# Will this change to a Trainium2 kernel pass its check?

The kernel runs 3 model parts in a row (unet, rnnt, qwen05) on the 8 cores of one Trainium2 chip. It is written with Tile and Bass and kept as a source tree under src/, which a build step joins into one file. The check builds it, runs it in the instruction-level simulator with the race detector on, and compares the outputs with a reference. The source before the change passes.

## The change

~~~diff
--- a/src/common/exchange.py
+++ b/src/common/exchange.py
@@ -1,31 +1,32 @@
 from contextlib import contextmanager
 GROUPS = [list(range(8))]
-RING = 8
+RING, LANES = 3, 13
 class Exchange:
     def __init__(self, k):
-        self.k, self.used, self.sent = k, 0, []
+        self.k, self.rounds = k, []
     @contextmanager
-    def open(self, outs, moves):
-        with self.k.tc.collective(replica_groups=GROUPS, shared_outs=[t[:] for t in outs], sems=RING + moves) as self.cc:
+    def open(self, outs):
+        with self.k.tc.collective(replica_groups=GROUPS, shared_outs=[t[:] for t in outs], sems=RING + LANES) as self.cc:
             yield
-            for i in range(max(0, len(self.sent) - RING), len(self.sent)):
+            for i in range(max(0, len(self.rounds) - RING), len(self.rounds)):
                 self.read(i)
-        assert self.used == moves, self.used
     def read(self, i):
-        self.cc.wait_inc(self.cc.sems[i % RING], self.k.nc.gpsimd.remote_dma_broadcast_local_sem_inc, acquire_for_writing=[self.sent[i]], block_collective=True)
-    def send(self, dst, src, sem, pattern):
-        if len(self.sent) >= RING:
-            self.read(len(self.sent) - RING)
-        local = self.cc.sems[len(self.sent) % RING]
-        self.sent.append(src)
-        return self.cc.remote_dma_broadcast_einops(dst, src, remote_sem=sem, local_sem=local, **pattern)
-    def gather(self, out, in_, pattern, hold=False):
-        self.move([(out, in_)], hold, repeat=pattern)
-    def scatter(self, out, in_, pattern):
-        self.move([(out, in_)], rearrange=pattern)
-    def move(self, moves, hold=False, **pattern):
-        sem = self.cc.sems[RING + self.used]
-        self.used += 1
-        count = sum(self.send(dst, src, sem, pattern) for dst, src in moves)
-        self.cc.wait_inc(sem, count, acquire=[dst for dst, _ in moves], block_collective=hold)
+        sources = self.rounds[i]
+        count = self.k.nc.gpsimd.remote_dma_broadcast_local_sem_inc * len(sources)
+        self.cc.wait_inc(self.cc.sems[i % RING], count, acquire_for_writing=sources, block_collective=True)
+    def gather(self, moves, pattern, hold=False):
+        self.round(moves, hold, repeat=pattern)
+    def scatter(self, moves, pattern):
+        self.round(moves, rearrange=pattern)
+    def round(self, moves, hold=False, **pattern):
+        n, lanes = len(self.rounds), {}
+        if n >= RING:
+            self.read(n - RING)
+        self.rounds.append([src for _, _, src in moves])
+        for lane, dst, src in moves:
+            sem, into = self.cc.sems[RING + lane], lanes.setdefault(lane, [0, []])
+            into[0] += self.cc.remote_dma_broadcast_einops(dst, src, remote_sem=sem, local_sem=self.cc.sems[n % RING], **pattern)
+            into[1].append(dst)
+        for lane, (count, dsts) in lanes.items():
+            self.cc.wait_inc(self.cc.sems[RING + lane], count, acquire=dsts, block_collective=hold)
 
--- a/src/qwen05/config.py
+++ b/src/qwen05/config.py
@@ -11,5 +11,6 @@
 EPS = 1e-6
 FILL = 20
 STEP_FILL = 2
+ROW, MIX, PART, LANES = 0, 2, 3, 6
 MASKED = -(2.0**100)
 
--- a/src/qwen05/down.py
+++ b/src/qwen05/down.py
@@ -9,5 +9,5 @@
             terms = ((h.hid[0:n, m, i * 128 : i * 128 + 128], w.down[0:n, m, cols]) for m, (_, n) in enumerate(cf.HT))
             line.wait(s.pe, s.pe.up(matmul.accumulate(k, ps[:, b, 0 : cf.WIDE], terms, gate=b == 0)))
             line.up(copy(h.part[i][:, cols], ps[:, b, 0 : cf.WIDE]))
-    k.x.scatter(h.parts[i][:], h.part[i][:], "R (S s) c -> S (R s) c")
+    k.x.scatter([(h.lane + cf.PART + i, h.parts[i][:], h.part[i][:])], "R (S s) c -> S (R s) c")
 
--- a/src/qwen05/finish.py
+++ b/src/qwen05/finish.py
@@ -1,3 +1,4 @@
+from src.qwen05 import config as cf
 def run(k, h):
-    k.x.gather(h.slots[:], h.h[:], "R t c -> S t R c")
+    k.x.gather([(h.lane + cf.ROW, h.slots[:], h.h[:])], "R t c -> S t R c")
 
--- a/src/qwen05/heads.py
+++ b/src/qwen05/heads.py
@@ -21,5 +21,5 @@
             s.finished(s.dve, done[3 - 2 * t], h.mix[t])
     if other.pool:
         norm.send(k, other.h)
-    k.x.move([(h.mixes[16 * t : 16 * t + 16, :, :], h.mix[t][:]) for t in (1, 0)], rearrange="R (S s) d -> S s R d")
+    k.x.scatter([(h.lane + cf.MIX, h.mixes[16 * t : 16 * t + 16, :, :], h.mix[t][:]) for t in (1, 0)], "R (S s) d -> S s R d")
 
--- a/src/qwen05/norm.py
+++ b/src/qwen05/norm.py
@@ -42,8 +42,7 @@
     pool = {"pool": other.pool} if other.pool else {}
     return order.section(k, pe=pe, act=act, dve=[*dve, *other.dve], **pool)
 def send(k, h):
-    for i, out in enumerate(h.hrows):
-        k.x.gather(out[:], h.h[16 * i : 16 * i + 16, :], "R s c -> S (R s) c")
+    k.x.gather([(h.lane + cf.ROW + i, out[:], h.h[16 * i : 16 * i + 16, :]) for i, out in enumerate(h.hrows)], "R s c -> S (R s) c")
 def first(k, p, h, sums):
     alone, at = Beside(k, p, h, 0), cf.ROWS * h.g
     with order.section(k, dve=[*alone.dve, sums], pool=alone.pool) as s:
--- a/src/qwen05/plan.py
+++ b/src/qwen05/plan.py
@@ -10,7 +10,7 @@
         self.down = put(f"q{i}_wd", [128, 5, cf.C], BF16)
 class Half:
     def __init__(self, put, first, shared, slots, g):
-        self.g, self.tiles = g, (2 * g, 2 * g + 1)
+        self.g, self.tiles, self.lane = g, (2 * g, 2 * g + 1), cf.LANES * g
         name = lambda n: f"q{'ab'[g]}_{n}"
         self.x, self.h = put(name("x"), [2 * cf.ROWS, cf.WIDE], F32), put(name("h"), [cf.ROWS, cf.C], BF16)
         self.sq, self.norm = put(name("sq"), [2 * cf.ROWS, cf.WIDE], BF16), put(name("norm"), [2 * cf.ROWS, 8], F32)
--- a/src/rnnt/config.py
+++ b/src/rnnt/config.py
@@ -9,6 +9,7 @@
 BANKS = ((3, 4, 5), (6, 7, 0))
 UP = 10
 EPS = 1e-5
+LANE = 12
 FILL = 8
 VECTORS = (("b_in", 20), ("b_mup", 10), ("g_m", 5), ("b_m", 5))
 
--- a/src/rnnt/down.py
+++ b/src/rnnt/down.py
@@ -29,5 +29,5 @@
 def send(k, p):
     with order.section(k, dve=[p.yrows, p.yout]) as s:
         s.dve.up(k.nc.vector.tensor_copy(p.yout[:], p.yrows[:]))
-    k.x.gather(p.slots[:], p.yout[:], "R t c -> S t R c")
+    k.x.gather([(cf.LANE, p.slots[:], p.yout[:])], "R t c -> S t R c")
 
--- a/src/schedule.py
+++ b/src/schedule.py
@@ -9,7 +9,6 @@
 from src.unet import layer as unet_layer
 from src.unet import load as unet_load
 from src.unet import plan as unet_plan
-MOVES = 49
 def run(tc, ins, outs):
     k = Kernel(tc, ins, outs)
     u, r, q = unet_plan.Plan(k), rnnt_plan.Plan(k), qwen_plan.Plan(k)
@@ -42,7 +41,7 @@
             send(qwen_load.down(k, w[0], 0) + qwen_load.projections(k, w[1], 1))
         elif i == 0 and stage == "down a":
             send(qwen_load.up(k, w[1], 1) + qwen_load.down(k, w[1], 1))
-    with tc.manual_schedule(), k.x.open(u.shared + r.shared + q.shared, MOVES):
+    with tc.manual_schedule(), k.x.open(u.shared + r.shared + q.shared):
         send(unet_load.first(k, u))
         k.table("Silu")
         unet_layer.run(k, u, in_unet)
--- a/src/unet/config.py
+++ b/src/unet/config.py
@@ -7,5 +7,6 @@
 LAST = 512
 MINE = 96
 FILL = (4, 4, 3, 2)
+RESID, MIX, ROWS = 10, 5, 3
 GAINS = ("g_r1", "b_r1", "b_c1c", "time", "g_r2", "b_r2", "b_c2c", "g_at", "b_at", "b_o")
 
--- a/src/unet/heads.py
+++ b/src/unet/heads.py
@@ -26,5 +26,5 @@
         counts = attend.run(k, s, items(p), p.p, p.pt, p.soft, None, beside)
         for t in range(6):
             s.finished(s.dve, counts[t], p.mix[t])
-    k.x.move([(p.mixes[16 * t : 16 * t + 16, :, :], p.mix[t][:]) for t in range(6)], rearrange="R (S s) d -> S s R d")
+    k.x.scatter([(cf.MIX, p.mixes[16 * t : 16 * t + 16, :, :], p.mix[t][:]) for t in range(6)], "R (S s) d -> S s R d")
 
--- a/src/unet/leave.py
+++ b/src/unet/leave.py
@@ -21,5 +21,5 @@
         s.dve.wait(s.pe, s.pe.up(turn.blocks(k, banks(1), [p.y[:, m, :] for m in range(5)], 128)))
         s.dve.up(nc.vector.tensor_copy(p.yrows[:], turn.view(banks(1), n, cf.C)))
 def send(k, p):
-    k.x.gather(p.slots[:], p.yrows[:], "R t c -> S t R c", hold=True)
+    k.x.gather([(cf.ROWS, p.slots[:], p.yrows[:])], "R t c -> S t R c", hold=True)
 
--- a/src/unet/norms.py
+++ b/src/unet/norms.py
@@ -11,8 +11,8 @@
 def banks(pair):
     return [pair[0:80, b, 0 : cf.HALF] for b in range(2)]
 def send(k, p, n):
-    for t, out in enumerate(p.every[n % 2]):
-        k.x.gather(out[:], p.h[n % 2][t :: cf.KT, :], "R p t -> S (R p) t")
+    x = n % 2
+    k.x.gather([(cf.KT * x + t, out[:], p.h[x][t :: cf.KT, :]) for t, out in enumerate(p.every[x])], "R p t -> S (R p) t")
     fill.run(k, k.arena.pairs[2], p.zeros, cf.FILL[n])
 def open_section(k, p, source, turned=()):
     small = [*p.norm, k.arena.pairs[3], k.c.groups, k.c.centers]
@@ -44,5 +44,5 @@
             out=p.res[:].rearrange("c r (n s) -> c n r s", s=16), in_=p.x[:].rearrange("c (n r s) -> c n r s", n=6, s=16),
             func=ACTF.Identity, bias=p.col["b_o"], scale=1.0))
     send(k, p, 2)
-    k.x.scatter(p.resid_d[:, :], p.res[:], "R c S t -> S (R c) t")
+    k.x.scatter([(cf.RESID, p.resid_d[:, :], p.res[:])], "R c S t -> S (R c) t")
 
~~~

## Review

The diff replaces one arrival semaphore per move by 13 lanes, most of them shared by several rounds, and shortens the ring of local semaphores from 8 sends to 3 rounds. The first question, from the calls in its hunks, is which lines of src/ issue or defer rounds, in which modules, and where KT, the number of norm lanes per parity, is set.

~~~text
$ grep -rnE 'k\.x\.|\.send\(|send\(|KT\b.*=|hrows|\.every|cf\.ROWS\b.*=|^ROWS|\.run\(k, h\)|finish' src
src/qwen05/down.py:12:    k.x.scatter(h.parts[i][:], h.part[i][:], "R (S s) c -> S (R s) c")
src/qwen05/norm.py:29:            s.finished(s.dve, done, h.h)
src/qwen05/norm.py:44:def send(k, h):
src/qwen05/norm.py:45:    for i, out in enumerate(h.hrows):
src/qwen05/norm.py:46:        k.x.gather(out[:], h.h[16 * i : 16 * i + 16, :], "R s c -> S (R s) c")
src/qwen05/norm.py:55:    send(k, h)
src/qwen05/config.py:3:KT = 7
src/qwen05/config.py:5:ROWS = 32
src/qwen05/layer.py:3:from src.qwen05 import finish
src/qwen05/layer.py:41:            finish.run(k, a)
src/qwen05/layer.py:47:    finish.run(k, b)
src/qwen05/project.py:14:        pe += [*h.hrows, k.c.ident, *columns.pairs(k)]
src/qwen05/project.py:21:            s.act.wait(s.pe, s.pe.up(matmul.accumulate(k, ps, ((wt[:, t, :], h.ht[:, t, :]) for t in range(cf.KT)), gate=j == 0)))
src/qwen05/plan.py:17:        self.hrows = [first(name(f"hrows{t}"), [128, cf.C], BF16) for t in range(2)]
src/qwen05/plan.py:31:        self.shared = [*self.hrows, self.mixes, *self.parts, self.slots]
src/qwen05/mixed.py:17:        norm.send(k, h)
src/qwen05/columns.py:12:            line.wait(s.pe, s.pe.up(turn.blocks(k, pair[:, b, :], [h.hrows[i][:, t * 128 : t * 128 + 128] for t in range(lo, hi)], 128)))
src/qwen05/columns.py:19:    with order.section(k, pe=[*h.hrows, k.c.ident, *pairs(k)], act=both, dve=both) as s:
src/qwen05/fold.py:20:        norm.send(k, h)
src/qwen05/up.py:13:        pe += [*h.hrows, k.c.ident, *columns.pairs(k)]
src/qwen05/finish.py:2:    k.x.gather(h.slots[:], h.h[:], "R t c -> S t R c")
src/qwen05/heads.py:21:            s.finished(s.dve, done[3 - 2 * t], h.mix[t])
src/qwen05/heads.py:23:        norm.send(k, other.h)
src/qwen05/heads.py:24:    k.x.move([(h.mixes[16 * t : 16 * t + 16, :, :], h.mix[t][:]) for t in (1, 0)], rearrange="R (S s) d -> S s R d")
src/schedule.py:20:            send(unet_load.second(k, u) + rnnt_load.w_in(k, r, 0, 2))
src/schedule.py:23:            send(unet_load.third(k, u))
src/schedule.py:25:            send(rnnt_load.w_in(k, r, 2, 5) + unet_load.fourth(k, u) + rnnt_load.first(k, r) + rnnt_load.second(k, r) + rnnt_load.third(k, r))
src/schedule.py:28:            send(qwen_load.vectors(k, q))
src/schedule.py:30:            send(rnnt_load.fourth(k, r) + qwen_load.projections(k, w[0], 0) + qwen_load.mixed(k, w[0], 0))
src/schedule.py:35:            rnnt_layer.send(k, r)
src/schedule.py:37:            send(qwen_load.up(k, w[0], 0))
src/schedule.py:39:            send(qwen_load.mixed(k, w[1], 1))
src/schedule.py:42:            send(qwen_load.down(k, w[0], 0) + qwen_load.projections(k, w[1], 1))
src/schedule.py:44:            send(qwen_load.up(k, w[1], 1) + qwen_load.down(k, w[1], 1))
src/schedule.py:45:    with tc.manual_schedule(), k.x.open(u.shared + r.shared + q.shared, MOVES):
src/schedule.py:46:        send(unet_load.first(k, u))
src/common/stream.py:17:    def send(self, groups):
src/common/order.py:20:    def finished(self, line, n, *tensors):
src/common/exchange.py:16:    def send(self, dst, src, sem, pattern):
src/common/exchange.py:29:        count = sum(self.send(dst, src, sem, pattern) for dst, src in moves)
(70 lines in all)
~~~

The list was cut at 40 of 70 lines: it shows qwen05 sends in down.py, norm.py, heads.py, mixed.py, fold.py and finish.py, but neither a unet sender nor unet's KT. The open block of the diff begins at src/schedule.py:45. This read asks in which order the unet, rnnt and qwen05 rounds are issued, which decides which rounds lie between two uses of a lane.

~~~text
$ cat -n src/schedule.py | sed -n '1,70p'
1	from src.common.kernel import Kernel
2	from src.qwen05 import layer as qwen_layer
3	from src.qwen05 import load as qwen_load
4	from src.qwen05 import plan as qwen_plan
5	from src.qwen05 import tables as qwen_tables
6	from src.rnnt import layer as rnnt_layer
7	from src.rnnt import load as rnnt_load
8	from src.rnnt import plan as rnnt_plan
9	from src.unet import layer as unet_layer
10	from src.unet import load as unet_load
11	from src.unet import plan as unet_plan
12	MOVES = 49
13	def run(tc, ins, outs):
14	    k = Kernel(tc, ins, outs)
15	    u, r, q = unet_plan.Plan(k), rnnt_plan.Plan(k), qwen_plan.Plan(k)
16	    w = [qwen_plan.Weights(k, i) for i in range(2)]
17	    send = k.stream.send
18	    def in_unet(stage):
19	        if stage == "conv1":
20	            send(unet_load.second(k, u) + rnnt_load.w_in(k, r, 0, 2))
21	            qwen_tables.fixed(k, q)
22	        elif stage == "conv2":
23	            send(unet_load.third(k, u))
24	        elif stage == "heads":
25	            send(rnnt_load.w_in(k, r, 2, 5) + unet_load.fourth(k, u) + rnnt_load.first(k, r) + rnnt_load.second(k, r) + rnnt_load.third(k, r))
26	    def in_rnnt(stage):
27	        if stage == "drive":
28	            send(qwen_load.vectors(k, q))
29	        elif stage == "steps":
30	            send(rnnt_load.fourth(k, r) + qwen_load.projections(k, w[0], 0) + qwen_load.mixed(k, w[0], 0))
31	    def in_qwen(i, stage):
32	        if stage == "start":
33	            qwen_tables.loaded(k, q, r.w_in)
34	        elif i == 0 and stage == "columns":
35	            rnnt_layer.send(k, r)
36	        elif i == 0 and stage == "project a":
37	            send(qwen_load.up(k, w[0], 0))
38	        elif i == 1 and stage == "project a":
39	            send(qwen_load.mixed(k, w[1], 1))
40	        elif i == 0 and stage == "up a":
41	            k.store(1, r.slots, range(4))
42	            send(qwen_load.down(k, w[0], 0) + qwen_load.projections(k, w[1], 1))
43	        elif i == 0 and stage == "down a":
44	            send(qwen_load.up(k, w[1], 1) + qwen_load.down(k, w[1], 1))
45	    with tc.manual_schedule(), k.x.open(u.shared + r.shared + q.shared, MOVES):
46	        send(unet_load.first(k, u))
47	        k.table("Silu")
48	        unet_layer.run(k, u, in_unet)
49	        k.table("Sigmoid")
50	        rnnt_layer.steps(k, r, u.y, u.yrows, in_rnnt)
51	        k.table("Exp")
52	        k.store(0, u.slots, range(6))
53	        rnnt_layer.mlp(k, r, q.halves)
54	        qwen_layer.run(k, q, w, r.sums, in_qwen)
55	        for h in q.halves:
56	            k.store(2, h.slots, h.tiles)
~~~

Lines 48 to 54 of schedule.py run unet, then the rnnt steps, then rnnt mlp, then qwen05, and line 35 sends rnnt's round at qwen05 stage "columns" of layer 0. qwen05/layer.py is imported at line 2. This read asks in which order the two halves' ROW, MIX and PART rounds are issued over the two layers and into finish.

~~~text
$ cat -n src/qwen05/layer.py | sed -n '1,50p'
1	from src.qwen05 import columns
2	from src.qwen05 import down
3	from src.qwen05 import finish
4	from src.qwen05 import fold
5	from src.qwen05 import heads
6	from src.qwen05 import mixed
7	from src.qwen05 import norm
8	from src.qwen05 import project
9	from src.qwen05 import up
10	FIRST, LAST = slice(0, 3), slice(3, 5)
11	def run(k, p, weights, sums, during):
12	    a, b = p.halves
13	    for h in (a, b):
14	        norm.first(k, p, h, sums)
15	    during(0, "start")
16	    for i, w in enumerate(weights):
17	        if i == 0:
18	            columns.run(k, a)
19	            during(i, "columns")
20	        project.run(k, p, a, w, turned=i == 0)
21	        during(i, "project a")
22	        if i == 0:
23	            columns.run(k, b)
24	        else:
25	            fold.run(k, p, b, 2 * i)
26	        heads.run(k, p, a, w)
27	        project.run(k, p, b, w, turned=i == 0)
28	        mixed.run(k, a, w)
29	        heads.run(k, p, b, w, norm.Beside(k, p, a, 2 * i + 1))
30	        k.table("Silu")
31	        up.run(k, p, a, w, FIRST)
32	        during(i, "up a")
33	        mixed.run(k, b, w, norm.Beside(k, p, b, 2 * i + 1))
34	        up.run(k, p, a, w, LAST)
35	        down.run(k, a, w, 0)
36	        during(i, "down a")
37	        down.run(k, a, w, 1)
38	        up.run(k, p, b, w, FIRST)
39	        fold.run(k, p, a, 2 if i == 0 else None)
40	        if i:
41	            finish.run(k, a)
42	        up.run(k, p, b, w, LAST)
43	        k.table("Exp")
44	        for t in range(2):
45	            down.run(k, b, w, t)
46	    fold.run(k, p, b)
47	    finish.run(k, b)
~~~

Line 48 of schedule.py calls unet_layer.run, imported at line 9 from src/unet/layer.py. Unet's lanes are KT times parity plus t for the norm rounds, 5 for the heads, 10 for the residue and 3 for the leave. This read asks in which order unet's norm rounds, heads, residue and leave are issued.

~~~text
$ cat -n src/unet/layer.py | sed -n '1,40p'
1	from src.common import fill
2	from src.unet import config as cf
3	from src.unet import conv
4	from src.unet import enter
5	from src.unet import heads
6	from src.unet import leave
7	from src.unet import norms
8	def run(k, p, during):
9	    pairs = k.arena.pairs
10	    enter.run(k, p)
11	    norms.first(k, p)
12	    conv.run(k, p.w1, p.every[0], pairs[0])
13	    during("conv1")
14	    norms.second(k, p, pairs[0])
15	    conv.run(k, p.w2, p.every[1], pairs[1])
16	    during("conv2")
17	    norms.third(k, p, pairs[1])
18	    k.table("Exp")
19	    heads.run(k, p)
20	    during("heads")
21	    leave.residual(k, p)
22	    fill.run(k, pairs[2], p.zeros, cf.FILL[3])
23	    leave.run(k, p)
24	    leave.send(k, p)
~~~

Unet issues norm rounds 0, 1, 2, the residue, heads and leave (layer.py:11-24); qwen05 issues a, b, then MIX, ROW and PART rounds in turn (layer.py:13-47). Hazards named: a lane's old wait met by a later round's increments, a reused local semaphore, sources overwritten before read(), gpsimd blocking. How does lib define wait_inc, from the diff, and what does block_collective choose?

~~~text
$ grep -rnE 'def wait_inc|block_collective|acquire_for_writing|remote_dma_broadcast_local_sem_inc|def remote_dma_broadcast_einops|def collective' lib/concourse
(library or docs, not printed)
~~~

The grep found wait_inc at lib/concourse/tile.py lines 727 to 806, with its contract from about line 607, and a rule on waits in open_sends.py near line 656. This read asks what a wait without block_collective does and which engine carries it.

~~~text
$ cat -n lib/concourse/tile.py | sed -n '600,679p'
(library or docs, not printed)
~~~

The grep pointed to lib/concourse/tile.py:727-806 as the body of wait_inc. This read asks which instructions it holds when block_collective is false, as for the diff's lane waits without hold.

~~~text
$ cat -n lib/concourse/tile.py | sed -n '727,806p'
(library or docs, not printed)
~~~

Tile.py:727-806 states that wait_inc on one of a block's own semaphores (not a kept one), without block_collective, executes nothing itself; on this core, later accesses to the buffers named in acquire= are held until what it announces has come in, as are some other instructions that its docstring lists. Unet's leave uses lane 3 (hold), PART a reuses it, and k.store(0, u.slots) reads in between. Which queue carries stores and loads, and where are unet's KT and its readers of resid_d, mixes and every?

~~~text
$ grep -rnE 'def store|dma_start|self\.queue|resid_d|\bp\.mixes|p\.slots|h\.slots|u\.slots|h\.parts|h\.mixes|^KT|self\.every|every\[|mixed\b.*\[|self\.shared|in (enumerate|zip)\(tensors' src
src/qwen05/down.py:12:    k.x.scatter(h.parts[i][:], h.part[i][:], "R (S s) c -> S (R s) c")
src/qwen05/config.py:3:KT = 7
src/qwen05/plan.py:31:        self.shared = [*self.hrows, self.mixes, *self.parts, self.slots]
src/qwen05/plan.py:51:        self.shared = [t for h in self.halves for t in h.shared]
src/qwen05/mixed.py:6:    pe = [h.mixes, h.mixt, w.o, k.c.ident, turned, pair]
src/qwen05/mixed.py:8:        s.dve.wait(s.pe, s.pe.up(turn.blocks(k, bank, [h.mixes[:, r, :] for r in range(cf.HEADS)], n)))
src/qwen05/fold.py:8:    with order.section(k, pe=[p.fold, *h.parts, pair], dve=[pair, h.x, *then.dve] + [h.h] * last, **act) as s:
src/qwen05/fold.py:12:                mm = nc.tensor.matmul(ps[rows, :], lhsT=p.fold[:, i, :], rhs=h.parts[i][:, b * cf.WIDE : (b + 1) * cf.WIDE], start=i == 0, stop=i == 1)
src/qwen05/finish.py:2:    k.x.gather(h.slots[:], h.h[:], "R t c -> S t R c")
src/qwen05/heads.py:24:    k.x.move([(h.mixes[16 * t : 16 * t + 16, :, :], h.mix[t][:]) for t in (1, 0)], rearrange="R (S s) d -> S s R d")
src/schedule.py:30:            send(rnnt_load.fourth(k, r) + qwen_load.projections(k, w[0], 0) + qwen_load.mixed(k, w[0], 0))
src/schedule.py:39:            send(qwen_load.mixed(k, w[1], 1))
src/schedule.py:52:        k.store(0, u.slots, range(6))
src/schedule.py:56:            k.store(2, h.slots, h.tiles)
src/common/stream.py:11:        self.tc, self.queue = k.tc, k.nc.sync
src/common/stream.py:21:                self.queue.wait_ge(self.gate, self.opened)
src/common/stream.py:26:                    self.queue.wait_ge(sem, counts[sem])
src/common/stream.py:28:                    self.queue.dma_start(out=load.out, in_=load.source).then_inc(sem, 16)
src/common/attend.py:17:    scored, peaks, exps, turned, copied, inverse, mixed, done = ([None] * total for _ in range(8))
src/common/attend.py:59:            mixed[n] = s.pe.up(matmul.accumulate(k, ps, ((pt[n % 2][:, r * rows : r * rows + rows], v) for r, v in enumerate(it.values))))
src/common/attend.py:60:            s.dve.wait(s.pe, mixed[n])
src/common/kernel.py:19:    def store(self, out, slots, blocks):
src/common/kernel.py:22:            self.nc.sync.dma_start(out=rows[n], in_=slots[i * 16 : i * 16 + 16, :, :])
src/rnnt/down.py:32:    k.x.gather(p.slots[:], p.yout[:], "R t c -> S t R c")
src/rnnt/config.py:3:KT = 5
src/rnnt/plan.py:29:        self.shared = [self.slots]
src/unet/config.py:4:KT = 5
src/unet/layer.py:12:    conv.run(k, p.w1, p.every[0], pairs[0])
src/unet/layer.py:15:    conv.run(k, p.w2, p.every[1], pairs[1])
src/unet/project.py:10:        src = every[t][:].rearrange("p (n r s) -> p n r s", r=8, s=16)[:, :, bass.ds(pid, 1), :]
src/unet/project.py:13:    pairs, every = k.arena.pairs, p.every[0]
src/unet/project.py:18:    nc, v, pairs, every = k.nc, k.nc.vector, k.arena.pairs, p.every[0]
src/unet/project.py:27:                mm = nc.tensor.matmul(pair[:, b, 0 : cf.HALF], lhsT=w[:, t, :], rhs=every[t][:, b * cf.HALF : (b + 1) * cf.HALF], start=t == 0, stop=t == cf.KT - 1)
src/unet/project.py:43:            mm = matmul.accumulate(k, ps[:, r * 192 : r * 192 + 192], ((every[t][:, at : at + 128], p.wv[:, t, :]) for t in range(cf.KT)))
src/unet/plan.py:23:        self.every = [[place(f"u_every{n}{t}", [128, 768], BF16) for t in range(5)] for n, place in enumerate(gathers)]
src/unet/plan.py:37:        self.resid_d = k.nc.dram_tensor("u_resid_d", [640, 96], F32)
src/unet/plan.py:40:        self.shared = [*self.every[0], *self.every[1], self.resid_d, self.mixes, self.slots]
src/unet/leave.py:6:    k.nc.sync.dma_start(out=p.resid[:], in_=p.resid_d[:, :].rearrange("(k p) t -> p k t", p=128))
src/unet/leave.py:9:    pe, n = [p.mixes, p.last, p.mixt, p.wo, p.y, k.c.ident, *pairs[:2]], cf.MINE
src/unet/leave.py:11:        pairs_of_heads = [p.mixes[:, 2 * r : 2 * r + 2, :].rearrange("t r d -> t (r d)") for r in range(4)]
(44 lines in all)
~~~

Answered: stores and stream loads share nc.sync (kernel.py:22, stream.py:28); unet KT is 5; leave.py:6 reads resid_d by sync, leave.py:9 mixes by PE, project.py:27 every[0] by PE matmul. Open: project.py:10's engine, and whether store(0) on sync waits on lane 3 itself when PART a increments it. How does lib say readers follow an executing wait, and what flags reused semaphores?

~~~text
$ grep -rnE 'def remote_wait_inc|data_deps_only|[Ss]emaphore race|different increments|could (also )?be met|SemaphoreRace|satisfied by' lib/concourse
(library or docs, not printed)
~~~

The grep pointed to SemaphoreRace in race_detector.pyi:42 and remote_wait_inc in bass.py:848 and bass_core_rust.pyi:350, without printing what they require. project.py:10's engine is still unread. How do the docs describe the race rule for a reused semaphore, and the way a reader on another queue, such as the sync store of u.slots, waits for arrivals on a lane?

~~~text
$ grep -rnE 'block_collective|wait_inc|[Ss]emaphore.{0,60}(race|reus)|(race|reus).{0,60}semaphore|unordered.{0,40}inc|increment.{0,60}(order|race)' docs
(library or docs, not printed)
~~~

The docs grep pointed to 02-tile.md:120, on what the engines of a critical section without done= wait for by default at entry. The detector's rule and the store's own wait were not shown. Sections in norm.py, heads.py and down.py come from order. Does order.section in src/common/order.py keep that default, or order each engine only by the tensors it names?

~~~text
$ cat -n src/common/order.py | sed -n '1,70p'
1	from contextlib import contextmanager
2	class Line:
3	    def __init__(self, tc, engine, name):
4	        self.engine, self.sem, self.n = engine, tc.alloc_semaphore(name), 0
5	    def up(self, inst):
6	        inst.then_inc(self.sem, 1)
7	        self.n += 1
8	        return self.n
9	    def wait(self, other, n):
10	        if n > 0:
11	            self.engine.wait_ge(other.sem, n)
12	    def own(self):
13	        self.wait(self, self.n)
14	class Lines:
15	    def __init__(self, tc):
16	        nc = tc.nc
17	        self.pe, self.act, self.dve = Line(tc, nc.tensor, "pe"), Line(tc, nc.scalar, "act"), Line(tc, nc.vector, "dve")
18	        self.pool = Line(tc, nc.gpsimd, "pool")
19	        self.early = []
20	    def finished(self, line, n, *tensors):
21	        self.early.append((line, n, tensors))
22	@contextmanager
23	def section(k, **uses):
24	    done, lines = {}, k.lines
25	    lines.early = []
26	    for name in uses:
27	        getattr(lines, name).n = 0
28	    with k.tc.tile_critical(done=done):
29	        yield lines
30	        for line, n, tensors in [(getattr(lines, e), getattr(lines, e).n, t) for e, t in uses.items()] + lines.early:
31	            done.setdefault((line.sem, n), []).extend(t[:] for t in tensors)
~~~

Order.py:28 opens tile_critical with done=, so the default entry waits of 02-tile.md:120, which are stated for a section without done=, are not shown for these sections. stream.py:11-28 issues gated loads on nc.sync: does it open its critical section with done= too, and can sync lag behind the next increments?

~~~text
$ cat -n src/common/stream.py | sed -n '1,50p'
1	from typing import NamedTuple
2	RING = 4
3	class Load(NamedTuple):
4	    tensor: object
5	    out: object
6	    source: object
7	def whole(tensor, source):
8	    return Load(tensor, tensor[:], source)
9	class Stream:
10	    def __init__(self, k):
11	        self.tc, self.queue = k.tc, k.nc.sync
12	        self.ring = [k.tc.alloc_semaphore(f"load{i}") for i in range(RING)]
13	        self.gate, self.opened, self.turn = k.tc.alloc_semaphore("gate"), 0, 0
14	    def open(self, inst):
15	        inst.then_inc(self.gate, 1)
16	        self.opened += 1
17	    def send(self, groups):
18	        done, counts = {}, {}
19	        with self.tc.tile_critical(done=done):
20	            if self.opened:
21	                self.queue.wait_ge(self.gate, self.opened)
22	            for group in groups:
23	                sem = self.ring[self.turn % RING]
24	                self.turn += 1
25	                if counts.get(sem):
26	                    self.queue.wait_ge(sem, counts[sem])
27	                for load in group:
28	                    self.queue.dma_start(out=load.out, in_=load.source).then_inc(sem, 16)
29	                counts[sem] = counts.get(sem, 0) + 16 * len(group)
30	                done[(sem, counts[sem])] = [t[:] for t in {load.tensor.name: load.tensor for load in group}.values()]
~~~

Stream.py:19 opens tile_critical with done= too; whether sync waits on lanes there, or lags, was not shown. Still unread: project.py:10's engine, the detector's rule, rnnt/down.py's import of cf and unet's placement. The question for the check is whether an intermediate round always separates two uses of a lane.

## Verdict

1. Rounds now share lanes out of 13 arrival semaphores and take three local semaphores in turn; before, each move had its own arrival semaphore, and the sends took eight local ones in turn.
2. Lane waits without hold execute nothing themselves (tile.py:727-806), so the order of reuse is looked for in the data; leave's wait, with hold, executes on Pool. Unet (layer.py:11-24, KT 5): norms take lanes 0-4, 5-9, 0-4; residue 10, heads 5, leave 3. conv2 lies between rounds sharing 5, the second norm round between uses of 0-4, heads between uses of 3.
3. Leave holds Pool, so each core's first qwen05 round follows it; PART a reuses lane 3 after that. leave.py:6 reads lane 10's data long before PART b.
4. In qwen05/layer.py:13-47 MIX separates ROW rounds, PART separates ROW from fold or finish, and ROW separates MIX and PART uses. Old arrivals therefore precede new ones.
5. Sync may wait late (kernel.py:22), and that weighs most: the old count is complete before new increments start, so likely no different increments meet it. The detector's rule was not read: open.
6. read(n - 3) executes on Pool for the full round before its local semaphore is reused; local completion needs no later round, so no cycle was found.
7. Sources: h[0] was already rewritten before the old reads of moves 2-4, likely ordered by arrivals. Memory placement, project.py:10 and the import of cf in rnnt/down.py stay open. It likely passes.

Forecast: passes.

## The check

~~~text
tile_stack_unet_rnnt_qwen05.py: 50 modules, 1386 lines
Relative error of output 0 in the simulator: 2.676e-03
Relative error of output 1 in the simulator: 3.648e-03
Relative error of output 2 in the simulator: 4.124e-03
1 passed
~~~

## What the pass rests on

The changed kernel passed, with relative errors of 2.676e-03, 3.648e-03 and 4.124e-03; a pass does not show why. Step 2 of the verdict put weight on lanes 0-4 and 5-9 alternating between consecutive norm rounds. This read of src/unet/norms.py asks what exact line sets the lane by parity, and which sections stand between the first and second norm rounds.

~~~text
$ cat -n src/unet/norms.py | sed -n '1,48p'
1	from concourse import mybir
2	from src.common import columns
3	from src.common import fill
4	from src.common import groupnorm
5	from src.common import order
6	from src.common import turn
7	from src.unet import config as cf
8	ALU, ACTF = mybir.AluOpType, mybir.ActivationFunctionType
9	def halves(t):
10	    return [t[:, 0 : cf.HALF], t[:, cf.HALF : cf.T]]
11	def banks(pair):
12	    return [pair[0:80, b, 0 : cf.HALF] for b in range(2)]
13	def send(k, p, n):
14	    x = n % 2
15	    k.x.gather([(cf.KT * x + t, out[:], p.h[x][t :: cf.KT, :]) for t, out in enumerate(p.every[x])], "R p t -> S (R p) t")
16	    fill.run(k, k.arena.pairs[2], p.zeros, cf.FILL[n])
17	def open_section(k, p, source, turned=()):
18	    small = [*p.norm, k.arena.pairs[3], k.c.groups, k.c.centers]
19	    return order.section(k, pe=[*small, *turned], dve=[*small, *source], pool=[p.w, k.c.neg_half], act=[p.w, *source])
20	def first(k, p):
21	    pair = k.arena.pairs[0]
22	    ps = turn.view(pair[:, 0, :], 80, cf.T)
23	    with open_section(k, p, [pair, p.pend], [p.rows, k.c.ident]) as s:
24	        groupnorm.stats(k, s, halves(ps), p)
25	        s.dve.wait(s.dve, columns.to_columns(k, s, p.cols[:], p.rows[:], 7))
26	        s.dve.up(k.nc.vector.tensor_add(p.pend[:], p.col["b_c1c"], p.col["time"]))
27	        groupnorm.run(k, s, halves(ps), p.h[0], halves(p.h[0]), p, p.col["g_r1"], p.col["b_r1"], ACTF.Silu, 7)
28	    send(k, p, 0)
29	    with order.section(k, dve=[pair, p.x]) as s:
30	        s.dve.up(k.nc.vector.tensor_copy(p.x[:], ps))
31	def second(k, p, pair):
32	    with open_section(k, p, [pair, p.pend]) as s:
33	        groupnorm.stats(k, s, banks(pair), p)
34	        groupnorm.run(k, s, banks(pair), p.h[1], halves(p.h[1]), p, p.col["g_r2"], p.col["b_r2"], ACTF.Silu, 7, pending=p.pend[:])
35	    send(k, p, 1)
36	def third(k, p, pair):
37	    with open_section(k, p, [p.x, pair, p.res]) as s:
38	        for part, conv in zip(halves(p.x), banks(pair)):
39	            s.dve.up(k.nc.vector.scalar_tensor_tensor(out=part, in0=conv, scalar=p.col["b_c2c"], in1=part, op0=ALU.add, op1=ALU.add))
40	        s.dve.own()
41	        groupnorm.stats(k, s, halves(p.x), p)
42	        groupnorm.run(k, s, halves(p.x), p.h[0], halves(p.h[0]), p, p.col["g_at"], p.col["b_at"], ACTF.Identity, 7)
43	        s.act.up(k.nc.scalar.activation(
44	            out=p.res[:].rearrange("c r (n s) -> c n r s", s=16), in_=p.x[:].rearrange("c (n r s) -> c n r s", n=6, s=16),
45	            func=ACTF.Identity, bias=p.col["b_o"], scale=1.0))
46	    send(k, p, 2)
47	    k.x.scatter([(cf.RESID, p.resid_d[:, :], p.res[:])], "R c S t -> S (R c) t")
~~~

The lib grep had pointed to SemaphoreRace in lib/concourse/race_detector.pyi:42, which stayed unread and left the detector's rule open in step 5 of the verdict. This read asks what the stub says raises SemaphoreRace, so that the forecast for two consecutive rounds sharing a lane rests on lines rather than on assumption.

~~~text
$ cat -n lib/concourse/race_detector.pyi | sed -n '1,80p'
(library or docs, not printed)
~~~

norms.py:14-15 show that the lane is cf.KT * x + t with x the parity; first, second and third send at lines 28, 35 and 46. race_detector.pyi shows sender clocks carried by remote DMAs, but not the exact rule. This try asks whether that parity term is what keeps round 1 arrivals from meeting round 0 waits.

The term cf.KT * x in src/unet/norms.py:15 puts consecutive norm rounds on disjoint lanes, so a core reuses lanes 0-4 after it has received a round that every peer sent after consuming round 0. Without it, round 1 follows round 0 on lanes 0-4 with no such round between. A fast core that has its own round 0 data may increment a peer's lane while a slow core's round 0 increment to that peer is still missing. The peer's reader of every[0][t] could then be released by the wrong increments, so the detector should report a SemaphoreRace.

~~~diff
--- a/src/unet/norms.py
+++ b/src/unet/norms.py
@@ -12,7 +12,7 @@
     return [pair[0:80, b, 0 : cf.HALF] for b in range(2)]
 def send(k, p, n):
     x = n % 2
-    k.x.gather([(cf.KT * x + t, out[:], p.h[x][t :: cf.KT, :]) for t, out in enumerate(p.every[x])], "R p t -> S (R p) t")
+    k.x.gather([(t, out[:], p.h[x][t :: cf.KT, :]) for t, out in enumerate(p.every[x])], "R p t -> S (R p) t")
     fill.run(k, k.arena.pairs[2], p.zeros, cf.FILL[n])
 def open_section(k, p, source, turned=()):
     small = [*p.norm, k.arena.pairs[3], k.c.groups, k.c.centers]
~~~

The build should succeed, and the simulator run should stop with SemaphoreRace on a collective semaphore of lanes 0-4, where a wait for unet's round 0 can meet increments of round 1 from another core.

~~~text
tile_stack_unet_rnnt_qwen05.py: 50 modules, 1386 lines
E   concourse.bass_interp.WorkerRaceCondition: Worker process crashed during simulation: 1 (exit code 1), 2 (exit code 1), 3 (exit code 1), 4 (exit code 1), 5 (exit code 1), 6 (exit code 1), 7 (exit code 1), 8 (exit code 1)
E   Worker 1 raised bass_rust.SemaphoreRace: core 2 (I-483) increments semaphore 113:collective_3_88 from 18 to 20 and is ordered neither after PE's earlier waits for it nor after every update those waits counted: on hardware it may be what one of them saw instead.
E   (The other workers' errors are in this exception's `raised`, and on stderr.)
1 failed
~~~

## Why

The changed kernel passes with src/unet/norms.py:15 choosing lane cf.KT * x + t: the first norm round, into every[0], uses lanes 0-4, and the second, into every[1], uses lanes 5-9. Lanes 0-4 return for the third round, after conv1 has read every[0] and conv2 has read every[1] (src/unet/layer.py:12-17). With cf.KT * x removed, worker 1 raised SemaphoreRace on collective_3_88: core 2's increment was ordered neither after PE's earlier waits nor after every update they counted. The message does not name the lane or round. That run does not isolate the other reused lanes, the hold on leave, or the ring of three local semaphores. In these versions, the first two norm rounds held with separate arrival semaphores, one per move before the change and by parity after it, and failed when both used lanes 0-4.

Read before the verdict: src/schedule.py:1-70, src/qwen05/layer.py:1-50, src/unet/layer.py:1-40, lib/concourse/tile.py:600-679, lib/concourse/tile.py:727-806, src/common/order.py:1-70, src/common/stream.py:1-50.
